# Will this change to a Trainium2 kernel pass its check?

The kernel runs 3 model parts in a row (qwen306, citri, f5) on the 8 cores of one Trainium2 chip. It is written with Tile and Bass and kept as a source tree under src/, which a build step joins into one file. The check builds it, runs it in the instruction-level simulator with the race detector on, and compares the outputs with a reference. The source before the change passes.

## The change

~~~diff
--- a/src/citri/output.py
+++ b/src/citri/output.py
@@ -2,23 +2,18 @@
 from src.common import kit
 from src.citri.config import CT
 from src.common.mm import turn_blocks
-from src.common.order import Section
 from src.qwen306 import late
 ACT = mybir.ActivationFunctionType
-def own_rows(k):
+def own_rows(k, s):
     nc, t, c, ar = k.nc, k.t, k.consts, k.arena
-    with Section(k, "own_rows") as s:
-        k.late.down(s, 0, 5)
-        k.late.down(s, 1, 3)
-        late.rows(k, s, 0, 64, 1)
-        turned = s.pe(turn_blocks(s, ar.bank16(6), [t["y1T"][:, i, :] for i in range(CT)]))
-        k.late.take(s, 0, 5)
-        k.late.take(s, 1, 3)
+    qwen = late.rows(k, s, 0, 64, 1)
+    turned = s.pe(turn_blocks(s, ar.bank16(6), [t["y1T"][:, i, :] for i in range(CT)]))
+    def take():
+        qwen()
         s.act.need(turned)
         m = s.act(nc.scalar.copy(t["y1all"][0:88, 0], ar.bank16(6)[0:88, 0:768]))
-        nc.scalar.preload_act_table(ACT.Exp)
         s.ends_at(m, t["y1all"], ar.psum[3])
-        s.ends_at(turned, t["y1T"], c.ident)
+    return take
 def rows(k):
     y = k.t["y1all"]
     return [(y[lo:hi], y[lo:hi, 0]) for lo, hi in ((0, 64), (72, 88))]
--- a/src/f5/attention.py
+++ b/src/f5/attention.py
@@ -1,6 +1,6 @@
 from concourse import mybir
 from src.common.mm import blocks, chain, cols, turn_blocks
-from src.common.norm import spread_rstd
+from src.common.norm import rstd_diagonal, spread
 from src.common.order import Section
 from src.common.warm import warm
 from src.f5.setup import scale_weights
@@ -11,27 +11,35 @@
     with Section(k, "f5_centre") as s:
         m = s.dve(nc.vector.scalar_tensor_tensor(out=f["hS"][:], in0=ar.bank(2)[:, 0:64].unsqueeze(1).to_broadcast([128, 6, 64]), scalar=-1.0, in1=k.t["y1T"][:, :, 0:64], op0=ALU.mult, op1=ALU.add))
         s.ends_at(m, f["hS"], ar.psum[1], k.t["y1T"])
-def norm(k):
+def norm(k, rows, fill):
     nc, f, ar = k.nc, k.f, k.arena
     with Section(k, "f5_norm") as s:
         k.late.project(s, "up", 2, 4)
         sq = s.act(nc.scalar.activation(f["sq"][:, 0:6, :], f["hS"][:], ACT.Square))
-        wide, m = spread_rstd(k, s, [f["sq"][:, i % 6, :] for i in range(KT)], [sq] * KT, 64, 1.0, EPS, 7, f["rs"], f["dg"])
+        rest = rstd_diagonal(k, s, [f["sq"][:, i % 6, :] for i in range(KT)], [sq] * KT, 64, 1.0, EPS, 7, f["rs"], f["dg"])
+        next(rest)
+        k.late.product(s, 2, 4)
+        take = rows(s)
+        wide, m = spread(k, s, f["dg"], 64, 7, next(rest))
         s.act.need(m)
         m = s.act(nc.scalar.copy(f["rsS"][:], wide))
         s.ends_at(m, f["rsS"], f["sq"], ar.psum[3], f["hS"])
-        k.late.product(s, 2, 4)
+        take()
+        nc.scalar.preload_act_table(ACT.Exp)
+        k.late.down(s, 0, 5)
+        k.late.take(s, 0, 5)
         marks = [s.dve(nc.vector.tensor_scalar(out=f["xb"][:, i, :], in0=k.t["y1T"][:, source(i), 0:64], scalar1=f["mb"][:, i : i + 1], scalar2=None, op0=ALU.add)) for i in range(KT)]
         s.ends_at(marks[-1], f["xb"], f["mb"], k.t["y1T"])
         s.ends_at(s.dve(nc.vector.memset(f["V"][:], 1.0)), f["V"])
         scale_weights(k, s)
+        s.sp.need(m)
+        k.stream.pump(s, fill)
 def qkv(k):
     with Section(k, "f5_qkv") as s:
         project_qkv(k, s)
 def project_qkv(k, s):
     nc, f, c, ar = k.nc, k.f, k.consts, k.arena
     item, loaded = k.stream.use(s, "fqkv")
-    warm(k, s, WARM["gather"], 5)
     s.pe.need(loaded)
     rstd = f["rsA"][:].rearrange("p r t -> p (r t)")
     biased, out = [], []
@@ -46,7 +54,7 @@
     def rope(j):
         s.pe.need(biased[j])
         m = s.pe(nc.tensor.matmul(ar.bank(3 + j), f["turn"][:], f["qb"][:, j, :], start=True, stop=True))
-        warm(k, s, WARM["turn"], 5)
+        k.late.down(s, 1, 7, ((1,), (2, 3))[j])
         s.dve.need(biased[j])
         a = s.dve(nc.vector.tensor_tensor(out=f["t1"][:, j, :], in0=f["qb"][:, j, :], in1=f["cosT"][:], op=ALU.mult))
         s.dve.need(m)
@@ -55,8 +63,8 @@
         out.append(s.dve(nc.vector.tensor_tensor(out=f["qkT"][:, j, :], in0=f["t1"][:, j, :], in1=f["t2"][:, j, :], op=ALU.add)))
     ready = [s.pe(project(j)) for j in range(3)]
     s.sp.need(ready[0])
-    k.stream.pump(s, "fdown1")
-    warm(k, s, WARM["turn"], 5)
+    k.stream.pump(s, "fdown0")
+    k.late.down(s, 1, 7, (0,))
     k.stream.free(s, "fqkv", ready[2])
     s.ends_at(ready[2], f["hA"])
     bias(0, ready[0], 1.0)
@@ -64,6 +72,7 @@
     rope(0)
     rope(1)
     read = bias(2, ready[2], 1.0)
+    k.late.take(s, 1, 7)
     s.ends_at(read, f["rsA"])
     s.ends_at(out[1], *(f[n] for n in ("t1", "t2", "turn", "cosT", "sinT", "qkT")), ar.psum[2])
     s.ends_at(biased[2], f["bias"], f["qn"], f["qb"])
@@ -172,7 +181,6 @@
         return self.out[last]
 def attention(k):
     with Section(k, "f5_attention") as s:
-        done = Columns(k, s).run()
-        s.sp.need(done)
-        k.stream.pump(s, "fdown3")
+        k.stream.pump(s, "fdown1")
+        Columns(k, s).run()
 
--- a/src/f5/config.py
+++ b/src/f5/config.py
@@ -5,7 +5,7 @@
 EPS = 1e-6
 SCALE = 0.125
 PARTS, WIDE = 4, 256
-WARM = {"square": 4, "gather": 8, "turn": 3, "fill": 3, "mix": 12}
+WARM = {"square": 4, "fill": 3, "mix": 12}
 SHIFT_A, SCALE_A, GATE_A, SHIFT_M, SCALE_M, GATE_M = range(6)
 def source(i):
     return i % 6
--- a/src/f5/mlp.py
+++ b/src/f5/mlp.py
@@ -32,6 +32,7 @@
             m = chain(s, cols(bank, i % 2, 64), [(cols(blocks(wo[r // 4][0].t, 4)[:, r % 4, :], i), f["mA"][:, r, :]) for r in range(KT)])
             if i == 0:
                 s.sp.need(s.pe(m))
+                k.stream.pump(s, "fdown3")
         last = s.pe(m)
         s.dve.need(last)
         for i in pair:
--- a/src/f5/plan.py
+++ b/src/f5/plan.py
@@ -63,5 +63,5 @@
     wo = [(f"fwo{j}", 4096, [(cut(4), rows(ins["f5_w_o"][512 * j : 512 * (j + 1), :]))]) for j in range(2)]
     up = [(f"fup{j}", 4096, [(cut(8), rows(ins["f5_w_up"][:, 512 * j : 512 * (j + 1)]))]) for j in range(4)]
     down = [(f"fdown{j}", 4096, [(cut(4), rows(ins["f5_w_down"][512 * j : 512 * (j + 1), :]))]) for j in range(4)]
-    return mod, [qkv, wo[0], up[0], wo[1], *up[1:], *down]
+    return mod, [qkv, *wo, *up, *down]
 
--- a/src/qwen306/late.py
+++ b/src/qwen306/late.py
@@ -40,10 +40,10 @@
         m = s.dve(self.k.nc.vector.scalar_tensor_tensor(out=hid[:, 4 * g : 4 * g + 4, :].rearrange("p k n -> p (k n)"), in0=self.sil(g)[:], scalar=0.5, in1=self.four(bank), op0=ALU.mult, op1=ALU.mult))
         s.ends_at(m, hid, self.sil(g), self.k.arena.psum[bank // 2])
         return m
-    def down(self, s, half, bank):
+    def down(self, s, half, bank, tiles=range(4)):
         k, hid = self.k, self.k.q["hidL"]
         items = [k.stream.use(s, f"down{j}")[0].t for j in range(HT // 4)]
-        for i in range(4):
+        for i in tiles:
             pairs = [(cols(blocks(items[kk // 4], 4)[:, kk % 4, :], 4 * half + i), hid[:, kk, :]) for kk in range(HT)]
             m = chain(s, cols(k.arena.bank(bank), i, N), pairs)
         m = self.mark(s, ("down", half), s.pe(m))
@@ -64,16 +64,18 @@
     s.pe.need(ready)
     wide = k.arena.bank16(bank)
     done = s.pe(turn_blocks(s, wide, [q["y0T"][:, kk, 0:hi] for kk in range(KT)]))
-    s.act.need(done)
-    for i, (c0, c1) in enumerate(PIECES):
-        m = s.act(nc.scalar.copy(q[f"y0all{i}"][lo:hi, 0], wide[lo:hi, c0:c1]))
-        s.ends_at(m, q[f"y0all{i}"])
     s.ends_at(done, q["y0T"], k.consts.ident)
-    s.ends_at(m, k.arena.psum[bank // 2])
+    def take():
+        s.act.need(done)
+        for i, (c0, c1) in enumerate(PIECES):
+            m = s.act(nc.scalar.copy(q[f"y0all{i}"][lo:hi, 0], wide[lo:hi, c0:c1]))
+            s.ends_at(m, q[f"y0all{i}"])
+        s.ends_at(m, k.arena.psum[bank // 2])
+    return take
 def finish(k):
     nc, q = k.nc, k.q
     with Section(k, "qwen_late") as s:
         m = s.dve(nc.vector.tensor_tensor(out=q["y0T"][:, :, EARLY:128], in0=q["xL"][:], in1=q["partRL"][:], op=ALU.add))
         s.ends_at(m, q["xL"], q["partRL"])
-        rows(k, s, 64, 128, 6, m)
+        rows(k, s, 64, 128, 6, m)()
 
--- a/src/schedule.py
+++ b/src/schedule.py
@@ -57,10 +57,9 @@
     mod = (f["mod"][:].rearrange("p (r f) -> p r f", r=8), f["modS"][:], "R p f -> S p R f")
     with exchange(k, t["parts"][:], mod[0], sems=2) as x:
         block(k, 0)
-        k.stream.fill("cdown12")
         sums(k, x)
         x.all_gather(mod, sem=1)
-    gate(k, 0, "fup1")
+    gate(k, 0, "fwo1")
     entry = [(f["hA"][:].rearrange("p r k t -> p r (k t)"), f["hS"][:].rearrange("p k t -> p (k t)"), "R p f -> S p R f"), (f["rsA"][:], f["rsS"][:], "R p f -> S p R f")]
     with exchange(k, t["parts"][:], *(out for out, _, _ in entry), sems=3) as x:
         block(k, 1)
@@ -68,15 +67,14 @@
         gate(k, 1, None, lambda s: setup.prepare(k, s), lambda s, i, ready: setup.mean(k, s, i, ready))
         f5_attention.centre(k)
         x.gather_each(entry[0], sem=1)
-        f5_attention.norm(k)
+        f5_attention.norm(k, lambda s: citri_output.own_rows(k, s), "fup3")
         x.gather_each(entry[1], sem=2, wait=True)
-        citri_output.own_rows(k)
 def f5(k):
     f, q, rows = k.f, k.q, (qwen_output.rows(k, 0, 64), citri_output.rows(k))
     with exchange(k, f["mA"][:], q["partRL"][:], *(out[:, 1:] for move in rows for out, _ in move), sems=5) as x:
         x.to_zero(*rows, sem=1, after=3)
+        f5_attention.qkv(k)
         x.to_partner((q["partRL"][:], q["partSL"][:]), sem=4)
-        f5_attention.qkv(k)
         qwen_output.store(k, "A")
         citri_output.store(k)
         f5_attention.attention(k)
~~~

## Review

The diff moves citri_output.own_rows into f5_attention.norm, swaps qkv ahead of x.to_partner, removes the cdown12 fill and changes the fill names. From the schedule hunk: in which order do the exchanges, gates, fills and row moves now stand in src/schedule.py, and which sections follow?

~~~text
$ cat -n src/schedule.py | sed -n '28,100p'
28	    k.stream.plan([*qplan.loads(k.ins), *blocks[0], *mod])
29	    k.stream.plan(blocks[1], cplan.PLACES)
30	    k.stream.plan(rest, fplan.PLACES)
31	    k.late = late.Late(k)
32	def run(k):
33	    plans(k)
34	    qwen(k)
35	    citri(k)
36	    f5(k)
37	def qwen(k):
38	    q = k.q
39	    start(k)
40	    k.rank(SP, ACT)
41	    own_x(k)
42	    k.stream.fill("up2")
43	    vectors(k)
44	    with exchange(k, q["mixRB"][:], q["mixRA"][:], sems=2) as x:
45	        Woven(k).run("cup01")
46	        for sem, half in enumerate("BA"):
47	            x.all_to_all([tuple(q[f"mix{side}{half}"][:].rearrange("p r h t -> p r (h t)") for side in "RS")], "R p S f -> S p R f", sem=sem)
48	    k.rank(DVE)
49	    qmlp.own_pass(k)
50	    with exchange(k, q["partR0"][:], q["partR1"][:], k.t["eA"][:], sems=3) as x:
51	        qmlp.partner_pass(k, x)
52	        qmlp.finish(k)
53	        k.stream.fill("cse1")
54	        halo.gather(k, x, 2)
55	def citri(k):
56	    t, f = k.t, k.f
57	    mod = (f["mod"][:].rearrange("p (r f) -> p r f", r=8), f["modS"][:], "R p f -> S p R f")
58	    with exchange(k, t["parts"][:], mod[0], sems=2) as x:
59	        block(k, 0)
60	        k.stream.fill("cdown12")
61	        sums(k, x)
62	        x.all_gather(mod, sem=1)
63	    gate(k, 0, "fup1")
64	    entry = [(f["hA"][:].rearrange("p r k t -> p r (k t)"), f["hS"][:].rearrange("p k t -> p (k t)"), "R p f -> S p R f"), (f["rsA"][:], f["rsS"][:], "R p f -> S p R f")]
65	    with exchange(k, t["parts"][:], *(out for out, _, _ in entry), sems=3) as x:
66	        block(k, 1)
67	        sums(k, x)
68	        gate(k, 1, None, lambda s: setup.prepare(k, s), lambda s, i, ready: setup.mean(k, s, i, ready))
69	        f5_attention.centre(k)
70	        x.gather_each(entry[0], sem=1)
71	        f5_attention.norm(k)
72	        x.gather_each(entry[1], sem=2, wait=True)
73	        citri_output.own_rows(k)
74	def f5(k):
75	    f, q, rows = k.f, k.q, (qwen_output.rows(k, 0, 64), citri_output.rows(k))
76	    with exchange(k, f["mA"][:], q["partRL"][:], *(out[:, 1:] for move in rows for out, _ in move), sems=5) as x:
77	        x.to_zero(*rows, sem=1, after=3)
78	        x.to_partner((q["partRL"][:], q["partSL"][:]), sem=4)
79	        f5_attention.qkv(k)
80	        qwen_output.store(k, "A")
81	        citri_output.store(k)
82	        f5_attention.attention(k)
83	        x.all_to_all([(f["mA"][:], f["mS"][:])], "R p S t -> S p R t")
84	    late.finish(k)
85	    parts, rows = [(f[f"y2all{i}"][:], f[f"y2all{i}"][:, 0]) for i in range(PARTS)], qwen_output.rows(k, 64, 128)
86	    with exchange(k, *(out[:, 1:] for out, _ in (*parts, *rows)), stream="out", sems=PARTS + 1) as x:
87	        x.enter_zero(*(out[:, 1:] for out, _ in (*parts, *rows)))
88	        x.to_zero(rows, sem=PARTS, entered=True)
89	        f5_mlp.mlp(k)
90	        qwen_output.store(k, "B")
91	        x.to_zero(*([part] for part in parts), entered=True)
92	    f5_output.store(k)
~~~

src/schedule.py line 78 sends partSL to the partner, and the change places qkv before it; rows are sent at line 77 with after=3. The late calls of the diff lie in src/qwen306/late.py. Which marks, banks and tiles do project, product, down, take and rows use there, and how does mark carry a partial down?

~~~text
$ cat -n src/qwen306/late.py | sed -n '1,80p'
1	from concourse import mybir
2	from src.common.mm import blocks, chain, cols, turn_blocks
3	from src.common.order import Section
4	from src.qwen306.config import EARLY, HT, KT, LATE, PIECES
5	ALU, ACT = mybir.AluOpType, mybir.ActivationFunctionType
6	N = 2 * LATE
7	class Late:
8	    def __init__(self, k):
9	        self.k, self.marks = k, {}
10	    def mark(self, s, key, mark):
11	        self.marks[key] = s, mark
12	        return mark
13	    def need(self, s, lane, *keys):
14	        lane.need(*(m for of, m in map(self.marks.get, keys) if of is s))
15	    def four(self, bank):
16	        return self.k.arena.bank(bank)[:, 0 : 4 * N]
17	    def sil(self, g):
18	        return self.k.q[f"silL{g % 2}"]
19	    def project(self, s, name, g, bank):
20	        k, h = self.k, self.k.q["h2L"]
21	        item, loaded = k.stream.use(s, f"{name}{g}")
22	        s.pe.need(loaded)
23	        for i in range(4):
24	            m = chain(s, cols(k.arena.bank(bank), i, N), [(cols(blocks(item.t, KT)[:, kk, :], i), h[:, :, kk, :]) for kk in range(KT)])
25	        m = self.mark(s, (name, g), s.pe(m))
26	        k.stream.free(s, f"{name}{g}", m)
27	        s.ends_at(m, h)
28	        return m
29	    def silu(self, s, g, bank):
30	        nc, sil = self.k.nc, self.sil(g)
31	        self.need(s, s.act, ("gate", g))
32	        m = s.act(nc.scalar.activation(sil[:], self.four(bank), ACT.Tanh, scale=0.5))
33	        s.dve.need(m)
34	        m = self.mark(s, ("silu", g), s.dve(nc.vector.scalar_tensor_tensor(out=sil[:], in0=sil[:], scalar=1.0, in1=self.four(bank), op0=ALU.add, op1=ALU.mult)))
35	        s.ends_at(m, sil, self.k.arena.psum[bank // 2])
36	        return m
37	    def product(self, s, g, bank):
38	        hid = self.k.q["hidL"]
39	        self.need(s, s.dve, ("up", g), ("silu", g))
40	        m = s.dve(self.k.nc.vector.scalar_tensor_tensor(out=hid[:, 4 * g : 4 * g + 4, :].rearrange("p k n -> p (k n)"), in0=self.sil(g)[:], scalar=0.5, in1=self.four(bank), op0=ALU.mult, op1=ALU.mult))
41	        s.ends_at(m, hid, self.sil(g), self.k.arena.psum[bank // 2])
42	        return m
43	    def down(self, s, half, bank):
44	        k, hid = self.k, self.k.q["hidL"]
45	        items = [k.stream.use(s, f"down{j}")[0].t for j in range(HT // 4)]
46	        for i in range(4):
47	            pairs = [(cols(blocks(items[kk // 4], 4)[:, kk % 4, :], 4 * half + i), hid[:, kk, :]) for kk in range(HT)]
48	            m = chain(s, cols(k.arena.bank(bank), i, N), pairs)
49	        m = self.mark(s, ("down", half), s.pe(m))
50	        for j in range(HT // 4):
51	            k.stream.free(s, f"down{j}", m)
52	        s.ends_at(m, hid)
53	    def take(self, s, half, bank):
54	        nc, q, four = self.k.nc, self.k.q, slice(4 * half, 4 * half + 4)
55	        acc = self.four(bank).rearrange("p (k n) -> p k n", k=4)
56	        self.need(s, s.act, ("down", half))
57	        m = s.act(nc.scalar.copy(q["partSL"][:, four, :], acc[:, :, LATE:N]))
58	        s.ends_at(m, q["partSL"])
59	        s.dve.need(m)
60	        m = s.dve(nc.vector.tensor_tensor(out=q["xL"][:, four, :], in0=acc[:, :, 0:LATE], in1=q["xL"][:, four, :], op=ALU.add))
61	        s.ends_at(m, q["xL"], self.k.arena.psum[bank // 2])
62	def rows(k, s, lo, hi, bank, ready=None):
63	    nc, q = k.nc, k.q
64	    s.pe.need(ready)
65	    wide = k.arena.bank16(bank)
66	    done = s.pe(turn_blocks(s, wide, [q["y0T"][:, kk, 0:hi] for kk in range(KT)]))
67	    s.act.need(done)
68	    for i, (c0, c1) in enumerate(PIECES):
69	        m = s.act(nc.scalar.copy(q[f"y0all{i}"][lo:hi, 0], wide[lo:hi, c0:c1]))
70	        s.ends_at(m, q[f"y0all{i}"])
71	    s.ends_at(done, q["y0T"], k.consts.ident)
72	    s.ends_at(m, k.arena.psum[bank // 2])
73	def finish(k):
74	    nc, q = k.nc, k.q
75	    with Section(k, "qwen_late") as s:
76	        m = s.dve(nc.vector.tensor_tensor(out=q["y0T"][:, :, EARLY:128], in0=q["xL"][:], in1=q["partRL"][:], op=ALU.add))
77	        s.ends_at(m, q["xL"], q["partRL"])
78	        rows(k, s, 64, 128, 6, m)
~~~

Late.down needs no mark of product, frees each down item at every call, and now runs as half 0 in f5_norm and as three pieces in f5_qkv. Those names use, free, pump and fill belong to a stream; where in src/ is it defined, and where are Section, rstd_diagonal and spread defined?

~~~text
$ grep -rnE 'class (Section|Stream|Lane|Loads?|Weights?)|def (use|free|pump|fill|plan|ends_at|need|rstd_diagonal|spread|spread_rstd|gate|exchange|gather_each|to_zero|to_partner|enter_zero|loads|places)\b|PLACES' src
src/citri/gate.py:30:def gate(k, b, fill, during=None, behind=None):
src/citri/plan.py:41:PLACES = {"cup10": WORK + 36864, "cup11": WORK + 43008, "cup12": 40960, "cdown10": 47104, "cse1": 53248, "cdown11": 114688, "cdown12": 120832}
src/citri/plan.py:42:def loads(ins):
src/schedule.py:29:    k.stream.plan(blocks[1], cplan.PLACES)
src/schedule.py:30:    k.stream.plan(rest, fplan.PLACES)
src/qwen306/plan.py:56:def loads(ins):
src/qwen306/late.py:13:    def need(self, s, lane, *keys):
src/common/norm.py:9:def rstd_diagonal(k, s, squares, ready, n, back, eps, bank, rs, diag, idle=0, spare=None):
src/common/norm.py:28:def spread(k, s, diag, n, bank, ready):
src/common/norm.py:34:def spread_rstd(k, s, squares, ready, n, back, eps, bank, rs, diag, idle=0, spare=None):
src/common/arena.py:24:    def plan(self, table, prefix, base=WORK):
src/common/stream.py:8:class Stream:
src/common/stream.py:13:    def plan(self, loads, elsewhere={}):
src/common/stream.py:25:    def fill(self, last):
src/common/stream.py:28:    def pump(self, s, last, engine=None):
src/common/stream.py:42:    def use(self, s, name):
src/common/stream.py:46:    def free(self, s, name, mark):
src/common/order.py:5:class Lane:
src/common/order.py:12:    def need(self, *marks):
src/common/order.py:17:class Section:
src/common/order.py:35:    def ends_at(self, mark, *tensors):
src/common/exchange.py:6:def exchange(k, *outs, stream=None, sems=1):
src/common/exchange.py:18:    def gather_each(self, *moves, sem=0, wait=False):
src/common/exchange.py:30:    def to_partner(self, *moves, sem=0):
src/common/exchange.py:38:    def enter_zero(self, *outs):
src/common/exchange.py:42:    def to_zero(self, *moves, sem=0, after=None, entered=False):
src/f5/mlp.py:19:def gate(f, chunk, i):
src/f5/plan.py:52:PLACES = {
src/f5/plan.py:56:def loads(ins):
~~~

The grep placed Stream in src/common/stream.py and Section in src/common/order.py, and citri's places at src/citri/plan.py line 41. From the stream hit: how do plan, fill and pump order and place loads, does pump wait for readers of the bytes it reuses, and what does a repeated free record?

~~~text
$ cat -n src/common/stream.py | sed -n '1,60p'
1	from src.common.arena import BF16, P, RING
2	from src.common.order import Section
3	SEMS = 12
4	class Item:
5	    def __init__(self, name, cols, parts):
6	        self.name, self.cols, self.parts = name, cols, parts
7	        self.at = self.t = self.sem = self.mark = self.section = self.freed = None
8	class Stream:
9	    def __init__(self, kit):
10	        self.kit = kit
11	        self.sems = [kit.tc.alloc_semaphore(f"ring{i}") for i in range(SEMS)]
12	        self.items, self.order, self.issued, self.head = {}, [], 0, 0
13	    def plan(self, loads, elsewhere={}):
14	        for name, cols, parts in loads:
15	            self.items[name] = item = Item(name, cols, parts)
16	            item.at, item.sem = elsewhere.get(name), self.sems[len(self.order) % SEMS]
17	            if item.at is None:
18	                item.at = self.head if self.head + 2 * cols <= RING else 0
19	                self.head = item.at + (2 * cols + 31) // 32 * 32
20	            item.t = self.kit.arena.at(f"w_{name}", [P, cols], BF16, item.at)
21	            self.order.append(item)
22	    def overwritten(self, item):
23	        end = item.at + 2 * item.cols
24	        return [o for o in self.order[: self.order.index(item)] if o.at < end and item.at < o.at + 2 * o.cols]
25	    def fill(self, last):
26	        with Section(self.kit, f"stream_{last}") as s:
27	            self.pump(s, last)
28	    def pump(self, s, last, engine=None):
29	        while self.issued < len(self.order):
30	            item = self.order[self.issued]
31	            self.issued += 1
32	            for before in self.overwritten(item):
33	                assert before.freed, f"{item.name} would overwrite {before.name}, still in use"
34	                if before.freed[0] is s:
35	                    s.sp.need(before.freed[1])
36	            for view, src in item.parts:
37	                item.mark = s.dma(item.sem, view(item.t), src, engine)
38	            item.section = s
39	            s.ends_at(item.mark, item.t)
40	            if item.name == last:
41	                return item
42	    def use(self, s, name):
43	        item = self.items[name]
44	        assert item.section is not None, f"{name} is not loaded yet"
45	        return item, (item.mark if item.section is s else None)
46	    def free(self, s, name, mark):
47	        self.items[name].freed = (s, mark)
48	        s.ends_at(mark, self.items[name].t)
~~~

Stream.free takes a section and a mark, and late.py calls ends_at and Lane.need; the grep placed both classes in src/common/order.py. What do need, Section entry and exit, and ends_at make an engine wait for, and does ends_at raise or merely record when a tile is ended twice?

~~~text
$ cat -n src/common/order.py | sed -n '1,60p'
1	from typing import NamedTuple
2	class Mark(NamedTuple):
3	    lane: object
4	    n: int
5	class Lane:
6	    def __init__(self, engine, sem):
7	        self.engine, self.sem, self.n, self.seen = engine, sem, 0, {}
8	    def __call__(self, inst):
9	        inst.then_inc(self.sem, 1)
10	        self.n += 1
11	        return Mark(self, self.n)
12	    def need(self, *marks):
13	        for m in marks:
14	            if m is not None and self.seen.get(m.lane, 0) < m.n:
15	                self.engine.wait_ge(m.lane.sem, m.n)
16	                self.seen[m.lane] = m.n
17	class Section:
18	    def __init__(self, kit, name):
19	        self.kit, self.name, nc = kit, name, kit.nc
20	        self.pe = Lane(nc.tensor, kit.sems["pe"])
21	        self.act = Lane(nc.scalar, kit.sems["act"])
22	        self.dve = Lane(nc.vector, kit.sems["dve"])
23	        self.pool = Lane(nc.gpsimd, kit.sems["pool"])
24	        self.sp = Lane(nc.sync, kit.sems["sp"])
25	        self.dmas, self.ends, self.done = {}, {}, {}
26	    def __enter__(self):
27	        self.guard = self.kit.tc.tile_critical(name=self.name, done=self.done)
28	        self.guard.__enter__()
29	        return self
30	    def dma(self, sem, out, in_, engine=None):
31	        lane = self.dmas.setdefault(id(sem), Lane(None, sem))
32	        (engine or self.kit.nc.sync).dma_start(out=out, in_=in_).then_inc(sem, 16)
33	        lane.n += 16
34	        return Mark(lane, lane.n)
35	    def ends_at(self, mark, *tensors):
36	        for t in tensors:
37	            self.ends[id(t)] = (t, mark)
38	    def __exit__(self, *exc):
39	        if exc[0] is None:
40	            for t, mark in self.ends.values():
41	                self.done.setdefault((mark.lane.sem, mark.n), []).append(t[:])
42	            for lane in (self.pe, self.act, self.dve, self.pool, self.sp, *self.dmas.values()):
43	                if lane.n:
44	                    self.done.setdefault((lane.sem, lane.n), [])
45	        return self.guard.__exit__(*exc)
~~~

stream.py lines 32-35: pump asserts only that earlier overlapping items are freed, and adds a wait of its own only for a free of the same section; order.py line 37 keeps the last mark. Down is now freed in f5_norm but read again in f5_qkv. At which offsets and sizes do items and fixed tiles lie?

~~~text
$ grep -rnE 'f?"(c|f)?(up|down|gate|q|k|v|o|wo|qkv|se|mod|w)[a-z]*(\{[a-z0-9]+\})*[0-9]*", [0-9A-Z*]|^ *(RING|WORK|KT|HT|LATE|EARLY|CT|PLACES)\b.*=|PLACES|return .*\[|"(fup|fdown|fwo|fqkv|down)|"(partSL|hidL|xL|y1all|y0T|y1T|silL|partRL)|stream\.(fill|pump|plan)\(' src
src/citri/mix.py:17:    return cols(k.arena.bank(0), i, COLS[b]) if i < 3 else k.arena.bank((1, 5, 4)[i - 3])[:, 0 : COLS[b]]
src/citri/mix.py:19:    return bank[:, 0 : 3 * n].rearrange("p (k n) -> p k n", k=3)
src/citri/mix.py:42:    k.late.project(s, "gate", 1, 4)
src/citri/mix.py:78:            k.late.project(s, "up", 1, 2)
src/citri/mix.py:104:            return s.dve(nc.vector.tensor_tensor(out=t["bias"][:, 4 * g : 4 * g + 4], in0=added, in1=c.span(f"b_up{b}")[:, 4 * g : 4 * g + 4], op=ALU.add))
src/citri/mix.py:114:            k.late.project(s, "gate", 2, 7)
src/citri/mix.py:197:    return f5.keep(k, s, k.arena.bank(AHEAD[1])[:, 384:390], mod)
src/citri/output.py:14:        turned = s.pe(turn_blocks(s, ar.bank16(6), [t["y1T"][:, i, :] for i in range(CT)]))
src/citri/output.py:18:        m = s.act(nc.scalar.copy(t["y1all"][0:88, 0], ar.bank16(6)[0:88, 0:768]))
src/citri/output.py:20:        s.ends_at(m, t["y1all"], ar.psum[3])
src/citri/output.py:21:        s.ends_at(turned, t["y1T"], c.ident)
src/citri/output.py:23:    y = k.t["y1all"]
src/citri/output.py:24:    return [(y[lo:hi], y[lo:hi, 0]) for lo, hi in ((0, 64), (72, 88))]
src/citri/output.py:29:            nc.sync.dma_start(out=out[first : first + 8 * n, :].rearrange("(r t) d -> t r d", t=n), in_=t["y1all"][slot : slot + n])
src/citri/gate.py:42:            k.stream.pump(s, fill)
src/citri/gate.py:69:                m = s.dve(nc.vector.scalar_tensor_tensor(out=t["y1T"][:, i, :], in0=yb[:, i, :], scalar=t["gate"][:, i : i + 1], in1=rest[:, i, :], op0=ALU.mult, op1=ALU.add))
src/citri/gate.py:71:            s.ends_at(m, t["y1T"], t["x1"], t["yb"], t["cen"])
src/citri/plan.py:38:    "y1T": (21824, [P, 6, 88], BF16),
src/citri/plan.py:40:IN_RING = {"y1all": (114688, [P, 8, 768], BF16)}
src/citri/plan.py:41:PLACES = {"cup10": WORK + 36864, "cup11": WORK + 43008, "cup12": 40960, "cdown10": 47104, "cse1": 53248, "cdown11": 114688, "cdown12": 120832}
src/citri/plan.py:44:        return lambda t: t[:, 0:3072].rearrange("p (k n) -> p k n", k=k)
src/citri/plan.py:49:            yield f"cup{b}{j}", 3072, [(cut(6), rows(ins[f"citri_w_up{b}"][:, 512 * j : 512 * (j + 1)]))]
src/citri/plan.py:51:            yield f"cdown{b}{j}", 3072, [(cut(4), rows(ins[f"citri_w_down{b}"][512 * j : 512 * (j + 1), :]))]
src/citri/plan.py:52:        yield f"cse{b}", 1344, [
src/citri/plan.py:57:    return list(block(0)), [up0, up1, up2, down0, se, down1, down2]
src/citri/halo.py:22:    nc.vector.tensor_copy(xc[:, :, 4:68], q["y0T"][:, 0:6, 0:64])
src/citri/halo.py:23:    nc.vector.tensor_copy(xc[:, :, 76:92], q["y0T"][:, 0:6, 64:80])
src/citri/halo.py:33:    s.ends_at(m, xc, q["y0T"], t["eA"])
src/schedule.py:24:    k.q = plan(qplan.TABLE, "q") | plan(qplan.IN_RING, "q", 0)
src/schedule.py:28:    k.stream.plan([*qplan.loads(k.ins), *blocks[0], *mod])
src/schedule.py:29:    k.stream.plan(blocks[1], cplan.PLACES)
src/schedule.py:30:    k.stream.plan(rest, fplan.PLACES)
src/schedule.py:42:    k.stream.fill("up2")
src/schedule.py:53:        k.stream.fill("cse1")
src/schedule.py:60:        k.stream.fill("cdown12")
src/schedule.py:63:    gate(k, 0, "fup1")
src/schedule.py:76:    with exchange(k, f["mA"][:], q["partRL"][:], *(out[:, 1:] for move in rows for out, _ in move), sems=5) as x:
src/schedule.py:78:        x.to_partner((q["partRL"][:], q["partSL"][:]), sem=4)
src/qwen306/config.py:3:KT = D // 128
src/qwen306/config.py:5:HT = HID // 128
(146 lines in all)
~~~

y1all lies in the ring from 114688, citri items with fixed places are listed, and schedule.py lines 28-30 plan the loads in three lists; the places of f5's fup and fdown items were cut off. What are the remaining places, and the qwen and f5 load lists?

~~~text
$ grep -rnE '^(RING|WORK|P|P, .*|KIB|BASE|HT|KT|D|HID|IN_RING|RESERVED|BF16.*) ?=|^    ("f(qkv|wo|up|down|mod)|\*\*)|PLACES =|for j in range|return (mod|list|\[)|yield|IN_RING|in_ring|blocks, *rest|blocks = |rest = |, (4096|8192|3072|2048|6144),|^PLACES|^    "(hidL|xL|partSL|partRL|y0all.*|h2L|part.*)":' src
src/citri/mix.py:23:        m = chain(s, cols(k.arena.bank(bank), i % 3, n), [(dg[:, j * CT + i, :], x(i)[:, j : j + n]) for j in range(TAPS)])
src/citri/mix.py:46:    m = chain(s, ar.bank(2)[:, 0:n], [(wide(j * CT + i), xc[:, i, j : j + n]) for i in range(CT) for j in range(TAPS)])
src/citri/mix.py:55:        yield cen
src/citri/mix.py:67:        yield m
src/citri/mix.py:97:        rest = rstd_diagonal(k, s, [t["sq"][:, i, :] for i in range(CT)], [sq[i // 3] for i in range(CT)], n, BACK, EPS, 3, t["rs"], t["diag"])
src/citri/mix.py:111:        for j in range(3):
src/citri/mix.py:142:        downs = [k.stream.use(s, f"cdown{b}{j}") for j in range(3)]
src/citri/mix.py:186:        for j in range(3):
src/citri/output.py:24:    return [(y[lo:hi], y[lo:hi, 0]) for lo, hi in ((0, 64), (72, 88))]
src/citri/gate.py:36:            x, yb, rest = t["x1"][:, :, 2 : 2 + n], t["yb"][:, :, 0:n], t["cen"][:, :, 0:n]
src/citri/plan.py:7:    **{f"y16{g}": (5248 + 576 * g, [P, 3, 96], BF16) for g in range(2)},
src/citri/plan.py:29:    "part": (20992, [P, 6], F32),
src/citri/plan.py:30:    "parts": (21024, [P, 8, 6], F32),
src/citri/plan.py:40:IN_RING = {"y1all": (114688, [P, 8, 768], BF16)}
src/citri/plan.py:41:PLACES = {"cup10": WORK + 36864, "cup11": WORK + 43008, "cup12": 40960, "cdown10": 47104, "cse1": 53248, "cdown11": 114688, "cdown12": 120832}
src/citri/plan.py:48:        for j in range(3):
src/citri/plan.py:49:            yield f"cup{b}{j}", 3072, [(cut(6), rows(ins[f"citri_w_up{b}"][:, 512 * j : 512 * (j + 1)]))]
src/citri/plan.py:50:        for j in range(3):
src/citri/plan.py:51:            yield f"cdown{b}{j}", 3072, [(cut(4), rows(ins[f"citri_w_down{b}"][512 * j : 512 * (j + 1), :]))]
src/citri/plan.py:52:        yield f"cse{b}", 1344, [
src/citri/plan.py:57:    return list(block(0)), [up0, up1, up2, down0, se, down1, down2]
src/schedule.py:24:    k.q = plan(qplan.TABLE, "q") | plan(qplan.IN_RING, "q", 0)
src/schedule.py:25:    k.t = plan(cplan.TABLE, "c") | plan(cplan.IN_RING, "c", 0)
src/qwen306/config.py:3:KT = D // 128
src/qwen306/config.py:5:HT = HID // 128
src/qwen306/output.py:4:    return [(y[lo:hi], y[lo:hi, 0]) for y in (k.q[f"y0all{i}"] for i in range(len(PIECES)))]
src/qwen306/mlp.py:18:    for j in range(GROUPS):
src/qwen306/mlp.py:50:    item = [k.stream.use(s, f"down{j}") for j in range(GROUPS)]
src/qwen306/mlp.py:68:            h, rest = oproj(k, s)
src/qwen306/mlp.py:96:        s.ends_at(last, q["hidP"], *(k.stream.items[f"down{j}"].t for j in range(GROUPS)))
src/qwen306/mlp.py:124:        s.ends_at(last, q["hidO"], *(k.stream.items[f"down{j}"].t for j in range(GROUPS)))
src/qwen306/plan.py:5:    **{f"xin{i}": (2048 * i, [P, 1024], BF16) for i in range(8)},
src/qwen306/plan.py:27:    **{f"prob{i}": (4096 * i, [P, 2, 1024], BF16) for i in range(2)},
src/qwen306/plan.py:32:    **{f"mix{side}{half}": (at, [P, 8, 2, 64], BF16)
src/qwen306/plan.py:43:    **{f"part{side}{i}": (at + 1920 * i, [P, (6, 2)[i], EARLY], F32) for side, at in (("S", 10624), ("R", 70144)) for i in range(2)},
src/qwen306/plan.py:45:    "h2L": (22880, [P, 2, 8, LATE], BF16),
src/qwen306/plan.py:46:    "hidL": (24416, [P, 12, 2 * LATE], BF16),
src/qwen306/plan.py:49:    "xL": (6656, [P, 8, LATE], F32),
src/qwen306/plan.py:50:    "partSL": (49152, [P, 8, LATE], F32),
src/qwen306/plan.py:51:    "partRL": (50688, [P, 8, LATE], F32),
(83 lines in all)
~~~

partSL lies at 49152 and partRL at 50688 of qwen's table, hidL at 24416; the output did not show RING, down's items or f5's places. From the changed return in src/f5/plan.py: which offsets do fqkv, fwo, fup and fdown and the f5 tiles take, and are they below hidL or partSL?

~~~text
$ cat -n src/f5/plan.py | sed -n '1,67p'
1	from src.common.arena import BF16, F32, P
2	from src.f5.config import PARTS, WIDE
3	KEPT = {
4	    "turn": (5504, [P, P], BF16),
5	    "cosT": (6144, [P, 512], BF16),
6	    "sinT": (7168, [P, 512], BF16),
7	}
8	TABLE = {
9	    "cnat": (74240, [P, 2, 4, 32], BF16),
10	    "c32": (66048, [32, 2, 512], BF16),
11	    "spread": (68096, [32, P], BF16),
12	    "th": (16128, [P, 8], F32),
13	    "sc16": (16160, [P, 8], BF16),
14	    "modS": (60992, [P, 6], F32),
15	    "mod": (16192, [P, 48], F32),
16	    "mod1": (61024, [P, 16], F32),
17	    "mb": (61088, [P, 16], F32),
18	    "bias": (61152, [P, 3], F32),
19	    "rs": (61184, [P, 1], F32),
20	    "sh16": (61216, [P, 8], BF16),
21	    "wt": (43008, [P, 384], F32),
22	    "xb": (0, [P, 8, 64], F32),
23	    "cen": (2048, [P, 8, 64], F32),
24	    "nrm": (4096, [P, 8, 64], F32),
25	    "sq": (8192, [P, 8, 64], BF16),
26	    "hS": (9216, [P, 6, 64], BF16),
27	    "rsS": (9984, [P, 64], F32),
28	    "rsA": (2048, [P, 8, 64], F32),
29	    "hA": (53824, [P, 8, 6, 64], BF16),
30	    "qn": (36864, [P, 3, 512], F32),
31	    "qb": (16384, [P, 3, 512], BF16),
32	    "t1": (45056, [P, 2, 512], BF16),
33	    "t2": (47104, [P, 2, 512], BF16),
34	    "qkT": (63488, [P, 2, 512], BF16),
35	    "V": (65536, [P, 4, 2, 66], BF16),
36	    "dg": (70912, [P, 64], F32),
37	    "row": (20480, [P, 2, 128], BF16),
38	    "mix": (20992, [P, 2, 128], BF16),
39	    "peak": (21504, [P, 8], BF16),
40	    "rinv": (21536, [P, 8], F32),
41	    "probT": (8192, [P, 2, 1024], BF16),
42	    "mS": (12288, [P, 8, 64], BF16),
43	    "mA": (13312, [P, 8, 64], BF16),
44	    "x2": (17408, [P, 8, 64], F32),
45	    "h2": (61440, [P, 8, 66], BF16),
46	    "bup": (60928, [P, 16], F32),
47	    "hid": (67840, [P, 16, 64], BF16),
48	    "y2T": (69888, [P, 8, 64], BF16),
49	    "x16": (71168, [P, 8, 64], BF16),
50	    **{f"y2all{i}": (36864 + 4096 * i, [64, 8, WIDE], BF16) for i in range(PARTS)},
51	}
52	PLACES = {
53	    "fqkv": 0, "fwo0": 57344, "fup0": 27264, "fwo1": 6144, "fup1": 14336,
54	    "fup2": 73728, "fup3": 81920, "fdown0": 65536, "fdown1": 90112, "fdown2": 98304, "fdown3": 106496,
55	}
56	def loads(ins):
57	    def cut(k, a=0, b=None):
58	        return lambda t: t[:].rearrange("p (k n) -> p k n", k=k)[:, :, a:b]
59	    def rows(w):
60	        return w.rearrange("(k p) n -> p k n", p=P)
61	    mod = [(f"fmod{j}", 3072, [(cut(4), rows(ins["f5_w_mod"][512 * j : 512 * (j + 1), :]))]) for j in range(2)]
62	    qkv = ("fqkv", 3072, [(cut(8, 128 * j, 128 * (j + 1)), rows(ins[f"f5_w_{n}"])) for j, n in enumerate("qkv")])
63	    wo = [(f"fwo{j}", 4096, [(cut(4), rows(ins["f5_w_o"][512 * j : 512 * (j + 1), :]))]) for j in range(2)]
64	    up = [(f"fup{j}", 4096, [(cut(8), rows(ins["f5_w_up"][:, 512 * j : 512 * (j + 1)]))]) for j in range(4)]
65	    down = [(f"fdown{j}", 4096, [(cut(4), rows(ins["f5_w_down"][512 * j : 512 * (j + 1), :]))]) for j in range(4)]
66	    return mod, [qkv, wo[0], up[0], wo[1], *up[1:], *down]
~~~

The partSL and hidL offsets were printed from src/qwen306/plan.py lines 46-50, and take writes partSL in two sections now. What sizes and order do qwen's own items have, down included, and do lines 24-66 put another live tile or an in-ring tile on those bytes?

~~~text
$ cat -n src/qwen306/plan.py | sed -n '24,70p'
24	    "mix": (34816, [P, 2, 256], BF16),
25	    "peak": (36416, [P, 16], F32),
26	    "rinv": (36480, [P, 16], F32),
27	    **{f"prob{i}": (4096 * i, [P, 2, 1024], BF16) for i in range(2)},
28	    "probT": (8192, [P, 2, 2048], BF16),
29	    "wsq": (53760, [P, 2048], BF16),
30	    "wsk": (64000, [P, 1024], BF16),
31	    "wsv": (18432, [P, 1024], BF16),
32	    **{f"mix{side}{half}": (at, [P, 8, 2, 64], BF16)
33	       for side, half, at in (("S", "A", 53760), ("S", "B", 55808), ("R", "A", 57856), ("R", "B", 59904))},
34	    "xo": (61952, [P, 1024], BF16),
35	    "xoT": (64000, [P, 8, 128], BF16),
36	    "x2T": (0, [P, 8, 128], F32),
37	    "sqT": (16384, [P, 8, 128], BF16),
38	    "h2T": (18432, [P, 8, 128], BF16),
39	    "hidO": (20480, [P, 12, EARLY], BF16),
40	    "hidP": (4096, [P, 12, EARLY], BF16),
41	    "h2P": (8576, [P, 8, EARLY], BF16),
42	    "h2S": (14720, [P, 8, EARLY], BF16),
43	    **{f"part{side}{i}": (at + 1920 * i, [P, (6, 2)[i], EARLY], F32) for side, at in (("S", 10624), ("R", 70144)) for i in range(2)},
44	    "sil": (36864, [P, 2, 4 * EARLY], F32),
45	    "h2L": (22880, [P, 2, 8, LATE], BF16),
46	    "hidL": (24416, [P, 12, 2 * LATE], BF16),
47	    "silL0": (26720, [P, 8 * LATE], F32),
48	    "silL1": (28256, [P, 8 * LATE], F32),
49	    "xL": (6656, [P, 8, LATE], F32),
50	    "partSL": (49152, [P, 8, LATE], F32),
51	    "partRL": (50688, [P, 8, LATE], F32),
52	    "rb": (30720, [P, 128], F32),
53	    "y0T": (31232, [P, 8, 128], BF16),
54	}
55	IN_RING = {f"y0all{i}": (at, [P, 8, c1 - c0], BF16) for i, (at, (c0, c1)) in enumerate(zip((40960, 47104, 53248), PIECES))}
56	def loads(ins):
57	    def cut(k):
58	        return lambda t: t[:].rearrange("p (k n) -> p k n", k=k)
59	    def rows(w):
60	        return w.rearrange("(k p) n -> p k n", p=P)
61	    out = [(f"w{w}", 8 * n, [(cut(8), ins[f"qwen306_w_{w}"].rearrange("(p k) n -> p k n", k=8))]) for w, _, n in QKV]
62	    for j in range(4):
63	        out.append((f"wo{j}", 4096, [(cut(4), rows(ins["qwen306_w_o"][512 * j : 512 * (j + 1), :]))]))
64	    for j in range(GROUPS):
65	        for w in ("gate", "up"):
66	            out.append((f"{w}{j}", 4096, [(cut(8), rows(ins[f"qwen306_w_{w}"][:, 512 * j : 512 * (j + 1)]))]))
67	    for j in range(GROUPS):
68	        out.append((f"down{j}", 4096, [(cut(4), rows(ins["qwen306_w_down"][512 * j : 512 * (j + 1), :]))]))
69	    return out
~~~

The late takes now run in f5_norm and f5_qkv, while citri's table from src/citri/plan.py shares the work area with qwen's. Which citri tiles lie on the bytes of hidL, xL and partSL, and do y1T and y1all share bytes with items that the stream loads later?

~~~text
$ cat -n src/citri/plan.py | sed -n '1,57p'
1	from src.citri.config import EDGE
2	from src.common.arena import BF16, F32, P, WORK
3	TABLE = {
4	    "dg0": (53760, [P, 30, 128], BF16),
5	    "dg1": (61440, [P, 30, 128], BF16),
6	    "xc0": (4096, [P, 6, 96], BF16),
7	    **{f"y16{g}": (5248 + 576 * g, [P, 3, 96], BF16) for g in range(2)},
8	    "eS": (6400, [P, 2, EDGE], BF16),
9	    "eA": (49152, [P, 12, 2, EDGE], BF16),
10	    "pre0": (8576, [P, 4, 92], F32),
11	    "cen": (10784, [P, 6, 92], F32),
12	    "sq": (35328, [P, 6, 128], BF16),
13	    "pre1": (14112, [P, 4, 92], F32),
14	    "bias": (15616, [P, 12], F32),
15	    "mean": (15680, [P, 92], F32),
16	    "rstd": (10048, [P, 92], F32),
17	    "h": (70080, [P, 6, 94], BF16),
18	    "hid": (71264, [P, 12, 94], BF16),
19	    "yb": (16384, [P, 6, 92], F32),
20	    "x1": (18592, [P, 6, 92], F32),
21	    "lsb": (16064, [P, 2, 6], F32),
22	    "sums": (20800, [P, 12, 2], F32),
23	    "g1": (20896, [P, 6], F32),
24	    "g16": (20928, [P, 6], BF16),
25	    "cx0": (51648, [P, 3, 88], BF16),
26	    "cx1": (52192, [P, 3, 88], BF16),
27	    "cy0": (52736, [P, 3, 88], BF16),
28	    "cy1": (53280, [P, 3, 88], BF16),
29	    "part": (20992, [P, 6], F32),
30	    "parts": (21024, [P, 8, 6], F32),
31	    "pool": (21216, [P, 6], F32),
32	    "pool16": (21248, [P, 6], BF16),
33	    "z16": (21280, [P, 1], BF16),
34	    "gate": (21312, [P, 6], F32),
35	    "lsh": (21344, [P, 2, 6], F32),
36	    "rs": (21408, [P, 1], F32),
37	    "diag": (21440, [P, 92], F32),
38	    "y1T": (21824, [P, 6, 88], BF16),
39	}
40	IN_RING = {"y1all": (114688, [P, 8, 768], BF16)}
41	PLACES = {"cup10": WORK + 36864, "cup11": WORK + 43008, "cup12": 40960, "cdown10": 47104, "cse1": 53248, "cdown11": 114688, "cdown12": 120832}
42	def loads(ins):
43	    def cut(k):
44	        return lambda t: t[:, 0:3072].rearrange("p (k n) -> p k n", k=k)
45	    def rows(w):
46	        return w.rearrange("(k p) n -> p k n", p=P)
47	    def block(b):
48	        for j in range(3):
49	            yield f"cup{b}{j}", 3072, [(cut(6), rows(ins[f"citri_w_up{b}"][:, 512 * j : 512 * (j + 1)]))]
50	        for j in range(3):
51	            yield f"cdown{b}{j}", 3072, [(cut(4), rows(ins[f"citri_w_down{b}"][512 * j : 512 * (j + 1), :]))]
52	        yield f"cse{b}", 1344, [
53	            (lambda t: t[:, 0:576].rearrange("p (k n) -> p k n", k=6), rows(ins[f"citri_w_sq{b}"])),
54	            (lambda t: t[0:96, 576:1344], ins[f"citri_w_ex{b}"][:, :]),
55	        ]
56	    up0, up1, up2, down0, down1, down2, se = block(1)
57	    return list(block(0)), [up0, up1, up2, down0, se, down1, down2]
~~~

Fixed places put fdown1 to fdown3 from 90112 to 114688. No f5 tile shares partSL or hidL bytes before y2all. fdown2 and fdown3 now load in f5's mlp section: do the readers there need their marks, and which banks and WARM keys do the f5 files use?

~~~text
$ grep -rnE 'stream\.(use|free)|loaded|fdown|fwo|bank\([0-9a-z+ ]*\)|WARM\[|pe\.need\(|with Section\(k, "f5_(mlp|qkv|attention)' src/f5
src/f5/mlp.py:12:    with Section(k, "f5_mlp") as s:
src/f5/mlp.py:23:    wo = [k.stream.use(s, f"fwo{j}") for j in range(2)]
src/f5/mlp.py:26:    warm(k, s, WARM["mix"], 5)
src/f5/mlp.py:27:    s.pe.need(*[x for _, x in wo])
src/f5/mlp.py:30:        bank, pair = ar.bank(g), range(2 * g, 2 * g + 2)
src/f5/mlp.py:42:        k.stream.free(s, f"fwo{j}", last)
src/f5/mlp.py:47:    acc = k.arena.bank(0)[:, 0:64]
src/f5/mlp.py:49:    warm(k, s, WARM["square"], 5)
src/f5/mlp.py:66:    items = [k.stream.use(s, f"fup{g}") for g in range(4)]
src/f5/mlp.py:68:        s.pe.need(items[g][1])
src/f5/mlp.py:71:            m = chain(s, cols(ar.bank(4 + g), i, 65), pairs, [h[kk // 4] for kk in range(k0, k1)], first=not k0, more=k1 < KT)
src/f5/mlp.py:75:        added, four = ar.bank(4 + g)[:, 0:260].rearrange("p (k n) -> p k n", k=4)[:, :, 64], slice(4 * g, 4 * g + 4)
src/f5/mlp.py:94:        m = s.dve(nc.vector.tensor_tensor(out=pre, in0=ar.bank(4 + g)[:, 0:260].rearrange("p (k n) -> p k n", k=4)[:, :, 0:64], in1=wide, op=ALU.mult))
src/f5/mlp.py:106:        k.stream.free(s, f"fup{g}", done[g])
src/f5/mlp.py:113:    downs = [k.stream.use(s, f"fdown{j}") for j in range(4)]
src/f5/mlp.py:117:            s.pe.need(gelu[kk // 4], downs[kk // 4][1])
src/f5/mlp.py:121:        s.pe.need(y[part])
src/f5/mlp.py:130:            s.pe.need(gelu[1])
src/f5/mlp.py:145:        k.stream.free(s, f"fdown{j}", last)
src/f5/setup.py:23:        s.pe.need(m, spread)
src/f5/setup.py:24:        s.dve.need(s.pe(nc.tensor.matmul(ar.bank(7), f["spread"][:], f["c32"][:, j, :], start=True, stop=True)))
src/f5/setup.py:25:        m = s.dve(nc.vector.tensor_copy(f[n][:], ar.bank(7)))
src/f5/setup.py:39:    s.pe.need(ready)
src/f5/setup.py:40:    w = [k.stream.use(s, f"fmod{j}") for j in range(2)]
src/f5/setup.py:41:    s.pe.need(*[loaded for _, loaded in w])
src/f5/setup.py:46:        k.stream.free(s, f"fmod{j}", last)
src/f5/setup.py:63:    item, loaded = k.stream.use(s, "fqkv")
src/f5/setup.py:64:    w, acc = blocks(item.t, KT), k.arena.bank(3)
src/f5/setup.py:66:    s.pe.need(loaded, sh)
src/f5/setup.py:77:    item = k.stream.use(s, "fqkv")[0]
src/f5/setup.py:89:    s.pe.need(ready)
src/f5/setup.py:91:        m = k.nc.tensor.matmul(k.arena.bank(2)[:, 0:64], k.consts.ones[:], k.t["y1T"][:, i, 0:64], start=i + again == 0, stop=i == 5)
src/f5/plan.py:53:    "fqkv": 0, "fwo0": 57344, "fup0": 27264, "fwo1": 6144, "fup1": 14336,
src/f5/plan.py:54:    "fup2": 73728, "fup3": 81920, "fdown0": 65536, "fdown1": 90112, "fdown2": 98304, "fdown3": 106496,
src/f5/plan.py:63:    wo = [(f"fwo{j}", 4096, [(cut(4), rows(ins["f5_w_o"][512 * j : 512 * (j + 1), :]))]) for j in range(2)]
src/f5/plan.py:65:    down = [(f"fdown{j}", 4096, [(cut(4), rows(ins["f5_w_down"][512 * j : 512 * (j + 1), :]))]) for j in range(4)]
src/f5/attention.py:12:        m = s.dve(nc.vector.scalar_tensor_tensor(out=f["hS"][:], in0=ar.bank(2)[:, 0:64].unsqueeze(1).to_broadcast([128, 6, 64]), scalar=-1.0, in1=k.t["y1T"][:, :, 0:64], op0=ALU.mult, op1=ALU.add))
src/f5/attention.py:29:    with Section(k, "f5_qkv") as s:
src/f5/attention.py:33:    item, loaded = k.stream.use(s, "fqkv")
src/f5/attention.py:34:    warm(k, s, WARM["gather"], 5)
(62 lines in all)
~~~

late.py lines 43-48 give down no wait on product, and the changed f5_norm issues both in one section, with the spread of the diagonal between them. From the changed import in src/f5/attention.py: which engine writes the diagonal after the first yield, and which mark does PE need before spread, hence before down?

~~~text
$ cat -n src/common/norm.py | sed -n '1,42p'
1	from concourse import mybir
2	from src.common.warm import warm
3	ALU = mybir.AluOpType
4	def mean_over_width(k, s, acc, tiles, ready):
5	    for i, t in enumerate(tiles):
6	        s.pe.need(ready[i * len(ready) // len(tiles)] if ready else None)
7	        m = k.nc.tensor.matmul(acc, k.consts.ones[:], t, start=i == 0, stop=i == len(tiles) - 1)
8	    return s.pe(m)
9	def rstd_diagonal(k, s, squares, ready, n, back, eps, bank, rs, diag, idle=0, spare=None):
10	    nc, c = k.nc, k.consts
11	    sums = k.arena.bank(bank)[0 : squares[0].shape[1], 0:1]
12	    for i, t in enumerate(squares):
13	        s.pe.need(ready[i])
14	        m = nc.tensor.matmul(sums, t, c.ones[:, 0:1], start=i == 0, stop=i == len(squares) - 1)
15	    m = s.pe(m)
16	    s.ends_at(m, c.ones)
17	    s.dve.need(m)
18	    warm(k, s, idle, spare)
19	    m = s.dve(nc.vector.tensor_scalar(out=rs[0:n, :], in0=sums[0:n, :], scalar1=back, scalar2=eps, op0=ALU.mult, op1=ALU.add))
20	    s.pool.need(m)
21	    m = s.pool(nc.gpsimd.tensor_tensor(out=rs[0:n, :], in0=rs[0:n, :], in1=c.minus_half[0:n, :], op=ALU.pow))
22	    s.ends_at(m, c.minus_half)
23	    yield m
24	    s.dve.need(m)
25	    m = s.dve(nc.vector.tensor_scalar(out=diag[0:n, 0:n], in0=c.ident32[0:n, 0:n], scalar1=rs[0:n, :], scalar2=None, op0=ALU.mult))
26	    s.ends_at(m, rs, c.ident32)
27	    yield m
28	def spread(k, s, diag, n, bank, ready):
29	    wide = k.arena.bank(bank)[:, 0:n]
30	    s.pe.need(ready)
31	    m = s.pe(k.nc.tensor.matmul(wide, k.consts.ones32[0:n, :], diag[0:n, 0:n], start=True, stop=True))
32	    s.ends_at(m, diag, k.consts.ones32, k.arena.psum[bank // 2])
33	    return wide, m
34	def spread_rstd(k, s, squares, ready, n, back, eps, bank, rs, diag, idle=0, spare=None):
35	    _, m = rstd_diagonal(k, s, squares, ready, n, back, eps, bank, rs, diag, idle, spare)
36	    return spread(k, s, diag, n, bank, m)
~~~

norm.py lines 24-27 put the diagonal on DVE, and spread makes PE wait for it; mlp.py line 117 waits for the fdown marks. The bank of project in f5_qkv, the remaining WARM uses and the exchange code were not shown, so they stay open. Does the changed kernel pass with the split down and the moved loads?

## Verdict

1. The change runs down half 0 and own_rows inside f5_norm, splits down half 1 over f5_qkv, sends partSL after f5_qkv, and moves f5 loads: fup0, fup1 and fdown1 to fdown3 later, fup2 and fup3 earlier.
2. hidL: own_rows was a later section than product. Now product stands on DVE before the diagonal (norm.py 24-27); spread makes PE wait for that later DVE mark (line 30), and down follows on PE. Closed.
3. Ring, the weightiest risk: norm frees down items that qkv still reads. Pumps in norm and qkv load fup0-fup3 and fdown0, at most 90112 (f5/plan.py 53-54). The qwen load list, with widths inferred for QKV, likely puts down0 at 90112. fup3 likely covers up2, whose same-section free pump awaits (stream.py 34-35). fdown1 follows qkv.
4. fdown2 and fdown3 now load in f5_mlp; mlp.py 117 waits for their marks. Closed.
5. partSL (49152, qwen306/plan.py 50) gets its second half in qkv (late.py 53-58), before to_partner. t2 ends at 47104+2048=49152. Closed.
6. y1T ends at DVE xb, which follows take, ACT, down and turned. Closed.
7. Open: bank 7 against project in qkv, remaining WARM uses, and the exchange's after=3 with qkv in between. Each is likely harmless.

Forecast: passes.

## The check

~~~text
tile_stack_qwen306_citri_f5.py: 34 modules, 2100 lines
Relative error of output 0 in the simulator: 3.097e-03
Relative error of output 1 in the simulator: 3.607e-03
Relative error of output 2 in the simulator: 4.467e-03
1 passed
~~~

## What the pass rests on

The changed kernel passed with three relative errors below 5e-03; the run did not show why. From the moved line with sem=4 in the diff: how does to_partner in src/common/exchange.py read its send tile?

~~~text
$ cat -n src/common/exchange.py | sed -n '1,64p'
1	from contextlib import contextmanager
2	from concourse import mybir
3	from concourse.replica_groups import CoreAddress, get_dma_mask_from_physical, logical_to_physical_core_id
4	ALL = [list(range(8))]
5	@contextmanager
6	def exchange(k, *outs, stream=None, sems=1):
7	    with k.tc.collective(replica_groups=ALL, shared_outs=list(outs), sems=sems, stream=stream, alternate_barrier_sems=True) as cc:
8	        yield Group(k, cc)
9	class Group:
10	    def __init__(self, k, cc):
11	        self.k, self.cc = k, cc
12	    def all_to_all(self, pairs, pattern, sem=0):
13	        inc = sum(self.cc.remote_dma_broadcast_einops(out, src, remote_sem=self.cc.sems[sem], rearrange=pattern) for out, src in pairs)
14	        self.cc.wait_inc(self.cc.sems[sem], inc, acquire=[out for out, _ in pairs])
15	    def all_gather(self, *moves, sem=0):
16	        inc = sum(self.cc.remote_dma_broadcast_einops(out, src, remote_sem=self.cc.sems[sem], repeat=pattern) for out, src, pattern in moves)
17	        self.cc.wait_inc(self.cc.sems[sem], inc, acquire=[out for out, _, _ in moves])
18	    def gather_each(self, *moves, sem=0, wait=False):
19	        for got, (out, src, pattern) in zip(self.cc.sems[sem:], moves):
20	            inc = self.cc.remote_dma_broadcast_einops(out, src, remote_sem=got, repeat=pattern)
21	            self.cc.wait_inc(got, inc, acquire=[out], block_collective=wait and out is moves[-1][0])
22	    def arms(self):
23	        for arm in self.k.tc.SwitchCoreId([mybir.EngineType.Pool]):
24	            rank, me = arm.logical % 8, arm.pa.phys
25	            def route(to, frm=me, arm=arm, rank=rank):
26	                phys = logical_to_physical_core_id(arm.logical - rank + to, arm.node_id_4)
27	                at = CoreAddress.from_physical(phys)
28	                return dict(pid=at.pnc, routing_id=at.rid, dma_engine_mask=get_dma_mask_from_physical(frm, phys))
29	            yield arm, rank, route
30	    def to_partner(self, *moves, sem=0):
31	        for _, rank, route in self.arms():
32	            way = route(rank ^ 1)
33	            for got, (out, src) in zip(self.cc.sems[sem:], moves):
34	                self.cc.remote_dma(out, src, remote_sem=got, **way)
35	            inc = way["dma_engine_mask"].bit_count()
36	        for got, (out, _) in zip(self.cc.sems[sem:], moves):
37	            self.cc.wait_inc(got, inc, acquire=[out])
38	    def enter_zero(self, *outs):
39	        for _, rank, _ in self.arms():
40	            if not rank:
41	                self.cc.wait_entry_barrier(synchronizes=list(outs))
42	    def to_zero(self, *moves, sem=0, after=None, entered=False):
43	        for arm, rank, route in self.arms():
44	            if not rank and not entered:
45	                self.cc.wait_entry_barrier(synchronizes=[out[:, 1:] for move in moves for out, _ in move])
46	            for got, move in zip(self.cc.sems[sem:], moves):
47	                if rank:
48	                    way = route(0)
49	                    sent = {} if after is None else dict(local_sem=self.cc.sems[after])
50	                    for out, src in move:
51	                        self.cc.remote_dma(out[:, rank], src, remote_sem=got, **way, **sent)
52	                    if sent:
53	                        self.cc.wait_inc(sent["local_sem"], len(move) * way["dma_engine_mask"].bit_count(), acquire_for_writing=[src for _, src in move], block_collective=True)
54	                else:
55	                    peers = [logical_to_physical_core_id(arm.logical + r, arm.node_id_4) for r in range(1, 8)]
56	                    inc = sum(route(0, frm=p)["dma_engine_mask"].bit_count() for p in peers)
57	                    self.cc.wait_inc(got, inc * len(move), acquire=[out[:, 1:] for out, _ in move])
~~~

The exchange file holds the send; the other side is the text of f5 in src/schedule.py as it passed. Do qkv and to_partner stand there on adjacent lines, each once?

~~~text
$ cat -n src/schedule.py | sed -n '62,90p'
62	    gate(k, 0, "fwo1")
63	    entry = [(f["hA"][:].rearrange("p r k t -> p r (k t)"), f["hS"][:].rearrange("p k t -> p (k t)"), "R p f -> S p R f"), (f["rsA"][:], f["rsS"][:], "R p f -> S p R f")]
64	    with exchange(k, t["parts"][:], *(out for out, _, _ in entry), sems=3) as x:
65	        block(k, 1)
66	        sums(k, x)
67	        gate(k, 1, None, lambda s: setup.prepare(k, s), lambda s, i, ready: setup.mean(k, s, i, ready))
68	        f5_attention.centre(k)
69	        x.gather_each(entry[0], sem=1)
70	        f5_attention.norm(k, lambda s: citri_output.own_rows(k, s), "fup3")
71	        x.gather_each(entry[1], sem=2, wait=True)
72	def f5(k):
73	    f, q, rows = k.f, k.q, (qwen_output.rows(k, 0, 64), citri_output.rows(k))
74	    with exchange(k, f["mA"][:], q["partRL"][:], *(out[:, 1:] for move in rows for out, _ in move), sems=5) as x:
75	        x.to_zero(*rows, sem=1, after=3)
76	        f5_attention.qkv(k)
77	        x.to_partner((q["partRL"][:], q["partSL"][:]), sem=4)
78	        qwen_output.store(k, "A")
79	        citri_output.store(k)
80	        f5_attention.attention(k)
81	        x.all_to_all([(f["mA"][:], f["mS"][:])], "R p S t -> S p R t")
82	    late.finish(k)
83	    parts, rows = [(f[f"y2all{i}"][:], f[f"y2all{i}"][:, 0]) for i in range(PARTS)], qwen_output.rows(k, 64, 128)
84	    with exchange(k, *(out[:, 1:] for out, _ in (*parts, *rows)), stream="out", sems=PARTS + 1) as x:
85	        x.enter_zero(*(out[:, 1:] for out, _ in (*parts, *rows)))
86	        x.to_zero(rows, sem=PARTS, entered=True)
87	        f5_mlp.mlp(k)
88	        qwen_output.store(k, "B")
89	        x.to_zero(*([part] for part in parts), entered=True)
90	    f5_output.store(k)
~~~

schedule.py gives the order of qkv and the send; take writes one half of partSL per call, as slices of four. Does the complete list over src/ show a writer of partSL besides take, and how large is EDGE, hence the bytes of eA?

~~~text
$ grep -rnE 'partSL|"eA"|\beA\b|^(EDGE|LATE|EARLY|N|HALO|TAPS|.*EDGE.*) ?=|late\.(take|down|product)\(' src
src/citri/mix.py:179:                k.late.product(s, 1, 2)
src/citri/config.py:3:TAPS = 5
src/citri/config.py:12:EDGE = 52
src/citri/plan.py:9:    "eA": (49152, [P, 12, 2, EDGE], BF16),
src/citri/halo.py:6:        m = s.dve(k.nc.vector.memset(k.t["eA"][:, record, ab, :], 0.0))
src/citri/halo.py:7:    s.ends_at(m, k.t["eA"])
src/citri/halo.py:18:    x.all_gather((record(k.t["eA"][:, 1:9]), k.t["eS"][:].rearrange("p a x -> p (a x)"), "R p f -> S p R f"), sem=sem)
src/citri/halo.py:21:    xc, e = t["xc0"], t["eA"]
src/citri/halo.py:33:    s.ends_at(m, xc, q["y0T"], t["eA"])
src/citri/halo.py:40:        flag = t["eA"][:, bass.ds(k.rank(kit.DVE) + record, 1), ab, 48:49].to_broadcast([128, 3, 2])
src/citri/halo.py:42:    s.ends_at(m, t["eA"], t[f"y16{g}"])
src/schedule.py:50:    with exchange(k, q["partR0"][:], q["partR1"][:], k.t["eA"][:], sems=3) as x:
src/schedule.py:77:        x.to_partner((q["partRL"][:], q["partSL"][:]), sem=4)
src/qwen306/mlp.py:123:        late.product(s, 0, 5)
src/qwen306/plan.py:50:    "partSL": (49152, [P, 8, LATE], F32),
src/qwen306/attention.py:6:EARLY = 3
src/qwen306/late.py:6:N = 2 * LATE
src/qwen306/late.py:57:        m = s.act(nc.scalar.copy(q["partSL"][:, four, :], acc[:, :, LATE:N]))
src/qwen306/late.py:58:        s.ends_at(m, q["partSL"])
src/f5/attention.py:21:        k.late.product(s, 2, 4)
src/f5/attention.py:29:        k.late.down(s, 0, 5)
src/f5/attention.py:30:        k.late.take(s, 0, 5)
src/f5/attention.py:57:        k.late.down(s, 1, 7, ((1,), (2, 3))[j])
src/f5/attention.py:67:    k.late.down(s, 1, 7, (0,))
src/f5/attention.py:75:    k.late.take(s, 1, 7)
~~~

exchange.py lines 30-37 showed that to_partner passes partSL whole to remote_dma; schedule.py lines 76-77 hold qkv and the send once each; late.py line 57 is the one writer found in src/. eA takes 12*2*52*2 = 2496 bytes from 49152, and halo.py line 42 ends it as well. What does the check report if the send stands before qkv?

The order of f5_attention.qkv before x.to_partner at src/schedule.py lines 76-77 guards the send of partSL. take of half 1 now runs inside f5_qkv (src/f5/attention.py line 75) and fills partSL[:, 4:8] (late.py lines 54-57). With the send first, remote_dma reads all of partSL while half 1 still holds bytes that lie inside the former eA, 49152 to 51648. The later write can at most wait for that read, so the kernel should fail with a bad read.

~~~diff
--- a/src/schedule.py
+++ b/src/schedule.py
@@ -73,8 +73,8 @@
     f, q, rows = k.f, k.q, (qwen_output.rows(k, 0, 64), citri_output.rows(k))
     with exchange(k, f["mA"][:], q["partRL"][:], *(out[:, 1:] for move in rows for out, _ in move), sems=5) as x:
         x.to_zero(*rows, sem=1, after=3)
+        x.to_partner((q["partRL"][:], q["partSL"][:]), sem=4)
         f5_attention.qkv(k)
-        x.to_partner((q["partRL"][:], q["partSL"][:]), sem=4)
         qwen_output.store(k, "A")
         citri_output.store(k)
         f5_attention.attention(k)
~~~

A bad read in the simulator is likely: the send of partSL should find its second half last written through another tensor, likely eA, reported as potentially conflicting; there should be no race message and no refusal at the build.

~~~text
tile_stack_qwen306_citri_f5.py: 34 modules, 2100 lines
E   concourse.bass_interp.WorkerFailure: Worker process crashed during simulation: 3 (exit code 1), 6 (exit code 1)
E   Worker 3 raised RuntimeError: Attempt to read data for sbuf tensor timed_kernel/q_partSL_169 (id: 80) accessed memory that's potentially conflicting with
E     - timed_kernel/c_eA_182 (debug: Some(OpDebugInfo(OpDebugInfoData { op_name: None, tensorizer_id: None, filename: Some("tile_stack_qwen306_citri_f5.py"), lineno: Some(24), bass_funcname: Some("common_arena__Arena.at"), kernel_name: Some("test_tile_stack_qwen306_citri_f5:timed_kernel"), 
E    [len(self.mem_ids) = 214]
E   caused by RuntimeError: in instruction I-9493: OpDebugInfo(OpDebugInfoData { op_name: None, tensorizer_id: None, filename: Some("tile_stack_qwen306_citri_f5.py"), lineno: Some(760), bass_funcname: Some("common_exchange__Group.to_partner"), kernel_name: Some("test_tile_stack_qwen306_citri_f5:timed_kernel"), 
E   (The other workers' errors are in this exception's `raised`, and on stderr.)
1 failed
~~~

## Why

In the changed kernel, Late.take fills partSL in two places: half 0 in f5_norm and half 1 in f5_qkv (src/f5/attention.py lines 30 and 75). src/schedule.py has qkv at line 76, ahead of to_partner at line 77, which hands the whole of partSL to remote_dma. With only those two lines swapped, worker 3 failed in to_partner: its read of q_partSL met bytes potentially conflicting with c_eA, a tile that also starts at 49152. The runs isolate this order alone; they do not isolate the other points, such as the wait of spread between product and down, or the moved fup and fdown loads.

In these runs, the send of partSL held where both takes stood ahead of to_partner, as in the source before the change, and failed where half 1 came after it.

Read before the verdict: src/schedule.py:28-100, src/qwen306/late.py:1-80, src/common/stream.py:1-60, src/common/order.py:1-60, src/f5/plan.py:1-67, src/qwen306/plan.py:24-70, src/citri/plan.py:1-57, src/common/norm.py:1-42.
